# Will this change to a Trainium2 kernel pass its check?

The kernel runs 3 model parts in a row (amd135, samvit, qwen05) on the 8 cores of one Trainium2 chip. It is written with Tile and Bass and kept as a source tree under src/, which a build step joins into one file. The check builds it, runs it in the instruction-level simulator with the race detector on, and compares the outputs with a reference. The source before the change passes.

## The change

~~~diff
--- a/src/amd135/mlp.py
+++ b/src/amd135/mlp.py
@@ -21,6 +21,8 @@
     if j >= 2:
         pe.wait_ge(s.hid, 4 * r + j - 1)
         pe.wait_ge(s.hx, 16 * r + 16)
+    elif j == 1:
+        pe.wait_ge(s.x, 2 * r + 1)
     for side, place in enumerate((gate, up)):
         for c in range(6):
             n, at = place(r, c)
@@ -30,7 +32,7 @@
                 if c == 0:
                     pe.wait_ge(s.ld[n % 10], 32 * (n // 10 + 1))
             rows = (t.hT, t.hB)[j // 2][:, c]
-            last = pe.matmul(t.bank(2 * (j % 2) + side), rows, row(k, n, at + 512 * (j % 2), 512), start=c == 0, stop=c == 5)
+            last = pe.matmul(t.bank(2 - 2 * (j % 2) + side), rows, row(k, n, at + 512 * (j % 2), 512), start=c == 0, stop=c == 5)
         last.then_inc(s.gu, 1)
 def turn(k, r, j):
     t, s = k.t, k.s
@@ -46,7 +48,7 @@
         n, at = down(r, c)
         if side == 1 and c == 0:
             pe.wait_ge(s.ld[n % 10], 32 * (n // 10 + 1))
-        last = wide(pe, t.pair(2 * side), t.hidT[:, 8 * side + c], row(k, n, at, 768), c == 0, c == 7)
+        last = wide(pe, t.pair(1 + side), t.hidT[:, 8 * side + c], row(k, n, at, 768), c == 0, c == 7)
     if c1 == 8:
         last.then_inc(s.dn, 1)
 def act(k, r):
@@ -62,7 +64,7 @@
             if j == 2:
                 a.wait_ge(s.rx, 16 * r + 16)
             over = (t.stat[:, 1:2], t.rB[:])[j // 2]
-            a.activation(t.sg[:, j % 2], t.bank(2 * (j % 2)), ACT.Silu, scale=over).then_inc(s.sg, 1)
+            a.activation(t.sg[:, j % 2], t.bank(2 - 2 * (j % 2)), ACT.Silu, scale=over).then_inc(s.sg, 1)
         if j:
             a.wait_ge(s.th, 4 * r + j)
             dst = t.hidT[:, 4 * j - 4 : 4 * j].rearrange("p c n -> p (c n)")
@@ -75,6 +77,6 @@
         v.wait_ge(s.sg, 4 * r + j + 1)
         if 4 * r + j >= 2:
             v.wait_ge(s.th, 4 * r + j - 1)
-        up_, over = t.bank(2 * (j % 2) + 1), (t.stat[:, 1:2], t.rB[:])[j // 2]
+        up_, over = t.bank(3 - 2 * (j % 2)), (t.stat[:, 1:2], t.rB[:])[j // 2]
         v.scalar_tensor_tensor(t.hid[:, j % 2, 0:512], up_, over, t.sg[:, j % 2], ALU.mult, ALU.mult).then_inc(s.hid, 1)
 
--- a/src/amd135/qkv.py
+++ b/src/amd135/qkv.py
@@ -10,6 +10,8 @@
     for i, (first, pair) in enumerate(((WQ, 2), (WV, 1))):
         n, _ = narrow(r, first)
         pe.wait_ge(s.ld[n % 10], 32 * (n // 10 + 1))
+        if i:
+            pe.wait_ge(s.x, 2 * r)
         for c in range(6):
             last = wide(pe, t.pair(pair), t.hT[:, c], row(k, *narrow(r, first + c), 768), c == 0, c == 5)
             if i == 0 and c in (1, 4):
--- a/src/common/halves.py
+++ b/src/common/halves.py
@@ -15,14 +15,15 @@
     k.act.copy(t.po[:], t.pair(2)[:, 0:768]).then_inc(s.po, 1)
     k.pool.wait_ge(s.po, i + 1)
     sends.to_neighbour(k, [(t.pr[:], t.po[:], s.px, 16)], s.lpx)
-def residual(k, i, ready, more):
+def rows16(k, i):
     t, s, v = k.t, k.s, k.dve
     v.wait_ge(s.px, 16 * i + 16)
     v.tensor_tensor(t.x[:], t.x[:], t.pr[:], ALU.add).then_inc(s.xr, 1)
     v.wait_ge(s.dn, 2 * i + 2)
     v.wait_ge(s.xr, i + 1)
-    v.tensor_tensor(t.xb[:], t.x[:], t.pair(0)[:, 0:768], ALU.add).then_inc(s.xb, 1)
-    if more:
-        v.wait_ge(s.xb, ready)
-        v.tensor_tensor(t.x[:], t.x[:], t.pair(0)[:, 0:768], ALU.add).then_inc(s.x, 1)
+    v.tensor_tensor(t.xb[:], t.x[:], t.pair(1)[:, 0:768], ALU.add).then_inc(s.xb, 1)
+def residual(k, ready):
+    t, s = k.t, k.s
+    k.dve.wait_ge(s.xb, ready)
+    k.dve.tensor_tensor(t.x[:], t.x[:], t.pair(1)[:, 0:768], ALU.add).then_inc(s.x, 1)
 
--- a/src/common/norm.py
+++ b/src/common/norm.py
@@ -22,12 +22,12 @@
 def turn(k, n, ready):
     t, s = k.t, k.s
     if n:
-        warm(k, 3, 5)
+        warm(k, 6, 5)
     k.pe.wait_ge(s.xb, ready)
     for half in range(2):
         flips(k.pe, t.bank16(6 + half), t.xb, 3 * half, 3, t.eye[:, 0], 6).then_inc(s.tp, 1)
-    if n:
-        warm(k, 3, 2)
+    if n % 2:
+        warm(k, 5, 2)
 def layer(k, n, i, need, rows, gain, bias):
     t, s, v = k.t, k.s, k.dve
     v.wait_ge(*need)
--- a/src/common/out.py
+++ b/src/common/out.py
@@ -26,11 +26,13 @@
         last = wide(k.pe, t.pair(0), t.mixT[:, c], row(k, *place(c), 768), c == 0 and bias is None, c == 5)
     if part:
         last.then_inc(s.o, 1)
+def rows16(k, r):
+    t, s = k.t, k.s
+    k.dve.wait_ge(s.o, r + 1)
+    k.dve.tensor_tensor(t.xb[:], t.x[:], t.pair(0)[:, 0:768], ALU.add).then_inc(s.xb, 1)
 def residual(k, r, ready=0):
     t, s = k.t, k.s
     k.dve.wait_ge(s.o, r + 1)
-    if ready:
-        k.dve.tensor_tensor(t.xb[:], t.x[:], t.pair(0)[:, 0:768], ALU.add).then_inc(s.xb, 1)
-        k.dve.wait_ge(s.xb, ready)
+    k.dve.wait_ge(s.xb, ready)
     k.dve.tensor_tensor(t.x[:], t.x[:], t.pair(0)[:, 0:768], ALU.add).then_inc(s.x, 1)
 
--- a/src/samvit/mlp.py
+++ b/src/samvit/mlp.py
@@ -25,12 +25,12 @@
         pe.wait_ge(s.hx, 48)
     elif j == 0:
         pe.wait_ge(s.ht, 2 * NORM + 4)
-    wide(pe, t.pair(j % 2), bias(k, B_UP + j % 2), t.brow, True, False)
+    wide(pe, t.pair(1 - j % 2), bias(k, B_UP + j % 2), t.brow, True, False)
     for c in range(6):
         n, at = up(c, j % 2)
         if j == 0 and c % 4 == 0:
             pe.wait_ge(s.ld[n % 10], 32 * (n // 10 + 1))
-        last = wide(pe, t.pair(j % 2), (t.hT, t.hB)[j // 2][:, c], row(k, n, at, 768), False, c == 5)
+        last = wide(pe, t.pair(1 - j % 2), (t.hT, t.hB)[j // 2][:, c], row(k, n, at, 768), False, c == 5)
     last.then_inc(s.gu, 1)
 def turn(k, j):
     t, s = k.t, k.s
@@ -40,7 +40,7 @@
     flips(k.pe, t.bank16(6 + j % 2), t.hid[:, j % 2], 0, 6, t.eye[:, 0], 6).then_inc(s.th, 1)
 def product(k, side, c0, c1):
     t, s, pe = k.t, k.s, k.pe
-    pair = t.pair(2 * side)
+    pair = t.pair(1 + side)
     if side == 0 and c0 == 0:
         wide(pe, pair, bias(k, B_DOWN), t.brow, True, False)
     if side == 1:
@@ -59,7 +59,7 @@
         a.wait_ge(s.gu, GU0 + j + 1)
         if j >= 2:
             a.wait_ge(s.th, HID0 + j - 1)
-        a.activation(t.hid[:, j % 2], t.pair(j % 2)[:, 0:768], ACT.Gelu_apprx_tanh).then_inc(s.hid, 1)
+        a.activation(t.hid[:, j % 2], t.pair(1 - j % 2)[:, 0:768], ACT.Gelu_apprx_tanh).then_inc(s.hid, 1)
     a.preload_act_table_set(EXP_LOG)
 def dve(k):
     t, s, v = k.t, k.s, k.dve
--- a/src/schedule.py
+++ b/src/schedule.py
@@ -41,6 +41,8 @@
                 pe.warm(k, 5, 18)
                 k.act.preload_act_table_set(norm.EXP_LOG)
             norm.rms(k, 2 * r, consts.gain(k, 6 * r))
+            if r:
+                halves.residual(k, 2 * r)
             if r == 0:
                 consts.build_turns(k)
             qkv.products(k, r)
@@ -57,15 +59,16 @@
             out.turn(k, r, 1)
             out.turned(k, r, 1)
             out.product(k, r, 1, weight)
-            out.residual(k, r, 2 * r + 1)
+            out.rows16(k, r)
             gather.release(k, r)
             norm.rms(k, 2 * r + 1, consts.gain(k, 12 + 6 * r))
+            out.residual(k, r, 2 * r + 1)
             halves.swap_rows(k, r, True)
             if r == 1:
                 consts.build_later(k)
             mlp.emit(k, r)
             halves.send_part(k, r)
-            halves.residual(k, r, 2 * r + 2, r < LAYERS - 1)
+            halves.rows16(k, r)
         finish.hand_over(k, 2 * LAYERS)
         for sem, n in ((s.lk, 48 * LAYERS), (s.lv, 64 * LAYERS), (s.crl, 16 * LAYERS)):
             k.pool.wait_ge(sem, n)
@@ -95,7 +98,7 @@
         halves.swap_rows(k, sam_config.ROUND, False)
         sam_mlp.emit(k)
         halves.send_part(k, sam_config.ROUND)
-        halves.residual(k, sam_config.ROUND, 7, False)
+        halves.rows16(k, sam_config.ROUND)
         sam_finish.hand_over(k)
         k.sp.wait_ge(s.y0a, 32)
         for sem, n in ((s.lpk, 16), (s.lpv, 16), (s.ly0, 4), (s.ly1, 4), (s.lhx, 80), (s.lpx, 48)):
~~~

## Review

The change moves PSUM pairs in the MLPs and postpones the in-place update of t.x. Which files make up src/, so that each place touched by the change can be found?

~~~text
$ wc -l src/*
    1 src/NAME
   40 src/amd135/attend.py
   49 src/amd135/columns.py
   17 src/amd135/config.py
    7 src/amd135/finish.py
   46 src/amd135/gather.py
   79 src/amd135/mlp.py
   21 src/amd135/plan.py
   83 src/amd135/qkv.py
   52 src/amd135/scores.py
  206 src/build.py
  124 src/common/arena.py
  119 src/common/consts.py
   19 src/common/ctx.py
   13 src/common/exchange.py
   27 src/common/halves.py
   10 src/common/kinds.py
   52 src/common/norm.py
   35 src/common/out.py
   17 src/common/pe.py
   13 src/common/routes.py
   22 src/common/sends.py
   22 src/common/signals.py
   47 src/common/softmax.py
   20 src/common/stream.py
   42 src/feed.py
   20 src/main.py
   11 src/qwen05/begin.py
   22 src/qwen05/cache.py
    6 src/qwen05/config.py
   21 src/qwen05/finish.py
   47 src/qwen05/mix.py
   42 src/qwen05/mlp.py
   19 src/qwen05/norm.py
   33 src/qwen05/out.py
   22 src/qwen05/plan.py
   43 src/qwen05/qkv.py
   55 src/qwen05/scores.py
   86 src/samvit/attend.py
   12 src/samvit/config.py
   10 src/samvit/finish.py
   69 src/samvit/mlp.py
   19 src/samvit/plan.py
   42 src/samvit/qkv.py
   12 src/samvit/swap.py
  151 src/schedule.py
 1925 total
~~~

The listing gave 46 files, with src/schedule.py at 151 lines holding the order of emission. In what order do its lines 1 to 80 emit norm, residual, swap, MLP and query products for the first model?

~~~text
$ cat -n src/schedule.py | sed -n '1,80p'
1	from src import feed
2	from src.amd135 import attend, finish, gather, mlp, plan, qkv
3	from src.amd135.config import LAYERS
4	from src.common import consts, halves, norm, out, pe
5	from src.common.kinds import BF, CORES, P
6	from src.qwen05 import begin, cache
7	from src.qwen05 import config as q_config
8	from src.qwen05 import finish as q_finish
9	from src.qwen05 import mix as q_mix
10	from src.qwen05 import mlp as q_mlp
11	from src.qwen05 import norm as q_norm
12	from src.qwen05 import out as q_out
13	from src.qwen05 import qkv as q_qkv
14	from src.qwen05 import scores as q_scores
15	from src.samvit import attend as sam_attend
16	from src.samvit import config as sam_config
17	from src.samvit import finish as sam_finish
18	from src.samvit import mlp as sam_mlp
19	from src.samvit import plan as sam_plan
20	from src.samvit import qkv as sam_qkv
21	from src.samvit import swap
22	AMD135 = """knock ring kg vg kt eye mask maskw vecs cs csr x xb hT ra rb kr qr kT vA qT mE mL mT pT rs4 mix mixT sg hid hidT stat
23	xs brow hank turn mnew tabT vrow gains hank32 cs2 tq tabB kn hB rB pr po"""
24	SAMVIT = "knock ring eye vecs brow hank x xb hT kT vA qT mE mT pT rs4 mix mixT hid hidT stat lnst xs kp vp kn kpos xq hB pr po"
25	QWEN05 = """ring eye vecs turn ones ones32 mnew stat kpos xq pgh pgx yq qx qa qs qm qh qk qc qg qn vt ma mb mc nm d28 qw qwn rq qo mx
26	ph px pt pgt sq hq yp yb yo"""
27	def first_meeting(k):
28	    t, nc = k.t, k.nc
29	    nc.gpsimd.memset(t.knock[:], 0.0)
30	    with k.tc.collective(replica_groups=[list(range(CORES))], shared_outs=[t.knocks[:]], sems=1) as cc:
31	        inc = cc.remote_dma_broadcast_einops(t.knocks[:], t.knock[:], remote_sem=cc.sems[0], repeat="R p f -> S p R f")
32	        cc.wait_inc(cc.sems[0], inc, acquire=[t.knocks[:]], block_collective=True)
33	def amd135(k):
34	    s = k.s
35	    shared = [d[:, :, :] for d in (*k.keys_all[0].values(), *k.keys_all[1].values(), *k.values_all[0], *k.values_all[1])]
36	    tensors = k.used(AMD135) + shared
37	    with k.tc.tile_critical(done=k.ended(tensors, (s.ep, s.ea, s.ev, s.eg, s.es))):
38	        feed.early(k)
39	        for r in range(LAYERS):
40	            if r == 0:
41	                pe.warm(k, 5, 18)
42	                k.act.preload_act_table_set(norm.EXP_LOG)
43	            norm.rms(k, 2 * r, consts.gain(k, 6 * r))
44	            if r == 0:
45	                consts.build_turns(k)
46	            qkv.products(k, r)
47	            qkv.turns(k, r)
48	            qkv.leave(k, r)
49	            if r == 0:
50	                consts.build_masks(k)
51	            gather.keys_and_values(k, r)
52	            if r == 0:
53	                consts.spread_bias(k)
54	            attend.emit(k, r)
55	            weight = lambda c, r=r: plan.narrow(r, plan.WO + c)
56	            out.product(k, r, 0, weight)
57	            out.turn(k, r, 1)
58	            out.turned(k, r, 1)
59	            out.product(k, r, 1, weight)
60	            out.residual(k, r, 2 * r + 1)
61	            gather.release(k, r)
62	            norm.rms(k, 2 * r + 1, consts.gain(k, 12 + 6 * r))
63	            halves.swap_rows(k, r, True)
64	            if r == 1:
65	                consts.build_later(k)
66	            mlp.emit(k, r)
67	            halves.send_part(k, r)
68	            halves.residual(k, r, 2 * r + 2, r < LAYERS - 1)
69	        finish.hand_over(k, 2 * LAYERS)
70	        for sem, n in ((s.lk, 48 * LAYERS), (s.lv, 64 * LAYERS), (s.crl, 16 * LAYERS)):
71	            k.pool.wait_ge(sem, n)
72	        k.pool.wait_ge(s.lxa, 16)
73	        k.close((s.dn, 4), (s.po, 2), (s.xb, 4))
74	def samvit(k):
75	    s = k.s
76	    tensors = k.used(SAMVIT) + [k.y0_all[:, :, :], k.y1_all[:, :, :]]
77	    with k.tc.tile_critical(done=k.ended(tensors, (s.ep, s.ea, s.ev, s.eg, s.es))):
78	        feed.late(k)
79	        k.pe.wait_ge(s.xb, 4)
80	        norm.layer(k, sam_config.NORM, 0, (s.xa, 16), k.t.xs, sam_config.G_A, sam_config.B_A)
~~~

The listing showed src/amd135/mlp.py with 79 lines, and the change alters its banks. Which banks does each half-product write, and who reads them behind which waits?

~~~text
$ cat -n src/amd135/mlp.py | sed -n '1,79p'
1	from src.amd135.plan import down, gate, up
2	from src.common.kinds import ACT, ALU
3	from src.common.norm import EXP_LOG
4	from src.common.pe import flips, wide
5	from src.common.stream import row
6	UNITS = 4
7	def emit(k, r):
8	    for j in range(UNITS):
9	        gate_up(k, r, j)
10	        if j:
11	            turn(k, r, j - 1)
12	    product(k, r, 1, 0, 4)
13	    turn(k, r, UNITS - 1)
14	    product(k, r, 0, 0, 3)
15	    product(k, r, 1, 4, 8)
16	    product(k, r, 0, 3, 8)
17	    act(k, r)
18	    dve(k, r)
19	def gate_up(k, r, j):
20	    t, s, pe = k.t, k.s, k.pe
21	    if j >= 2:
22	        pe.wait_ge(s.hid, 4 * r + j - 1)
23	        pe.wait_ge(s.hx, 16 * r + 16)
24	    for side, place in enumerate((gate, up)):
25	        for c in range(6):
26	            n, at = place(r, c)
27	            if j == 0:
28	                if side == 0 and c % 3 == 0:
29	                    pe.wait_ge(s.ht, 4 * r + 3 + c // 3)
30	                if c == 0:
31	                    pe.wait_ge(s.ld[n % 10], 32 * (n // 10 + 1))
32	            rows = (t.hT, t.hB)[j // 2][:, c]
33	            last = pe.matmul(t.bank(2 * (j % 2) + side), rows, row(k, n, at + 512 * (j % 2), 512), start=c == 0, stop=c == 5)
34	        last.then_inc(s.gu, 1)
35	def turn(k, r, j):
36	    t, s = k.t, k.s
37	    k.pe.wait_ge(s.hid, 4 * r + j + 1)
38	    if j >= 2:
39	        k.pe.wait_ge(s.hT2, 4 * r + j - 1)
40	    flips(k.pe, t.bank16(6 + j % 2), t.hid[:, j % 2], 0, 4, t.eye[:, 0], 4).then_inc(s.th, 1)
41	def product(k, r, side, c0, c1):
42	    t, s, pe = k.t, k.s, k.pe
43	    if side == 1:
44	        pe.wait_ge(s.hT2, 4 * r + 3 + c0 // 4)
45	    for c in range(c0, c1):
46	        n, at = down(r, c)
47	        if side == 1 and c == 0:
48	            pe.wait_ge(s.ld[n % 10], 32 * (n // 10 + 1))
49	        last = wide(pe, t.pair(2 * side), t.hidT[:, 8 * side + c], row(k, n, at, 768), c == 0, c == 7)
50	    if c1 == 8:
51	        last.then_inc(s.dn, 1)
52	def act(k, r):
53	    t, s, a = k.t, k.s, k.act
54	    a.preload_act_table(ACT.Silu)
55	    a.wait_ge(s.rs, 2 * r + 2)
56	    a.wait_ge(s.hk, 8)
57	    for j in range(UNITS + 1):
58	        if j < UNITS:
59	            a.wait_ge(s.gu, 8 * r + 2 * j + 1)
60	            if 4 * r + j >= 2:
61	                a.wait_ge(s.hid, 4 * r + j - 1)
62	            if j == 2:
63	                a.wait_ge(s.rx, 16 * r + 16)
64	            over = (t.stat[:, 1:2], t.rB[:])[j // 2]
65	            a.activation(t.sg[:, j % 2], t.bank(2 * (j % 2)), ACT.Silu, scale=over).then_inc(s.sg, 1)
66	        if j:
67	            a.wait_ge(s.th, 4 * r + j)
68	            dst = t.hidT[:, 4 * j - 4 : 4 * j].rearrange("p c n -> p (c n)")
69	            a.copy(dst, t.bank16(6 + (j - 1) % 2)[:, 0:512]).then_inc(s.hT2, 1)
70	    a.preload_act_table_set(EXP_LOG)
71	def dve(k, r):
72	    t, s, v = k.t, k.s, k.dve
73	    for j in range(UNITS):
74	        v.wait_ge(s.gu, 8 * r + 2 * j + 2)
75	        v.wait_ge(s.sg, 4 * r + j + 1)
76	        if 4 * r + j >= 2:
77	            v.wait_ge(s.th, 4 * r + j - 1)
78	        up_, over = t.bank(2 * (j % 2) + 1), (t.stat[:, 1:2], t.rB[:])[j // 2]
79	        v.scalar_tensor_tensor(t.hid[:, j % 2, 0:512], up_, over, t.sg[:, j % 2], ALU.mult, ALU.mult).then_inc(s.hid, 1)
~~~

The listing showed src/amd135/qkv.py with 83 lines, and the change adds a wait on s.x there. Which pairs do its products write?

~~~text
$ cat -n src/amd135/qkv.py | sed -n '1,80p'
1	from src.amd135.plan import WK, WQ, WV, narrow
2	from src.common.kinds import ACT, ALU, P
3	from src.common.pe import flips, wide
4	from src.common.stream import row
5	PIECES = 3
6	def products(k, r):
7	    t, s, pe = k.t, k.s, k.pe
8	    pe.wait_ge(s.po, r)
9	    keys(k, r)
10	    for i, (first, pair) in enumerate(((WQ, 2), (WV, 1))):
11	        n, _ = narrow(r, first)
12	        pe.wait_ge(s.ld[n % 10], 32 * (n // 10 + 1))
13	        for c in range(6):
14	            last = wide(pe, t.pair(pair), t.hT[:, c], row(k, *narrow(r, first + c), 768), c == 0, c == 5)
15	            if i == 0 and c in (1, 4):
16	                keys_side(k, r, c // 3)
17	        last.then_inc(s.qkv, 1)
18	        if i == 0:
19	            keys_side(k, r, 2)
20	    queries_side(k, r)
21	def keys(k, r):
22	    t, s, pe = k.t, k.s, k.pe
23	    n, _ = narrow(r, WK)
24	    pe.wait_ge(s.ld[n % 10], 32 * (n // 10 + 1))
25	    for bank, c0, c1, done in ((1, 0, 256, s.k0), (0, 256, 768, s.qkv)):
26	        for c in range(6):
27	            if bank and c % 3 == 0:
28	                pe.wait_ge(s.ht, 4 * r + 1 + c // 3)
29	            rhs = row(k, *narrow(r, WK + c), 768)[:, c0:c1]
30	            last = pe.matmul(t.bank(bank)[:, 0 : c1 - c0], t.hT[:, c], rhs, start=c == 0, stop=c == 5)
31	        last.then_inc(done, 1)
32	def keys_side(k, r, g):
33	    t, s = k.t, k.s
34	    k.pe.wait_ge(s.kr, 4 * r + g + 1)
35	    if g == 2:
36	        k.pe.wait_ge(s.kt, 3 * r + 1)
37	    flips(k.pe, t.bank16(6 + g % 2), t.kr, 2 * g, 2, t.eye[:, 0]).then_inc(s.tk, 1)
38	def queries_side(k, r):
39	    t, s = k.t, k.s
40	    k.pe.wait_ge(s.kr, 4 * r + 4)
41	    k.pe.wait_ge(s.kt, 3 * r + 2)
42	    flips(k.pe, t.bank16(7), t.qr, 0, 6, t.eye[:, 0]).then_inc(s.tk, 1)
43	def turn(k, src, which, c0, c1, out, n):
44	    t, s, v = k.t, k.s, k.dve
45	    h = (c1 - c0) // 64
46	    quarter = lambda ap: ap.rearrange("p (h t e) -> p h t e", t=2, e=32)
47	    src, a, b = quarter(src), quarter(t.ra[:, c0:c1]), quarter(t.rb[:, c0:c1])
48	    cos = t.csr[:, 2 * which].unsqueeze(1).unsqueeze(1).broadcast_to([P, h, 2, 32])
49	    sin = t.csr[:, 2 * which + 1].unsqueeze(1).broadcast_to([P, h, 32])
50	    v.tensor_tensor(a, src, cos, ALU.mult)
51	    v.scalar_tensor_tensor(b[:, :, 0], src[:, :, 1], -1.0, sin, ALU.mult, ALU.mult)
52	    v.tensor_tensor(b[:, :, 1], src[:, :, 0], sin, ALU.mult).then_inc(s.rp, 1)
53	    v.wait_ge(s.rp, n + 1)
54	    v.tensor_tensor(out[:, c0:c1], t.ra[:, c0:c1], t.rb[:, c0:c1], ALU.add).then_inc(s.kr, 1)
55	def turns(k, r):
56	    t, s, v = k.t, k.s, k.dve
57	    v.wait_ge(s.rs, 2 * r + 1)
58	    v.tensor_scalar(t.csr[:], t.cs[:], t.stat[:, 1:2], None, ALU.mult).then_inc(s.cs, 1)
59	    v.wait_ge(s.k0, r + 1)
60	    v.wait_ge(s.cs, r + 1)
61	    for g in range(PIECES):
62	        if g == 1:
63	            v.wait_ge(s.qkv, 3 * r + 1)
64	        src = t.bank(0)[:, 256 * g - 256 : 256 * g] if g else t.bank(1)[:, 0:256]
65	        turn(k, src, 0, 256 * g, 256 * g + 256, t.kr, 4 * r + g)
66	    v.wait_ge(s.qkv, 3 * r + 2)
67	    v.wait_ge(s.kr, 4 * r + 3)
68	    turn(k, t.pair(2)[:, 0:768], 1, 0, 768, t.qr, 4 * r + 3)
69	    v.wait_ge(s.tk, 4 * r + 4)
70	    v.tensor_copy(t.qT[:].rearrange("p c n -> p (c n)"), t.bank16(7)[:, 0:768]).then_inc(s.qt, 1)
71	def leave(k, r):
72	    t, s, a = k.t, k.s, k.act
73	    a.wait_ge(s.rs, 2 * r + 1)
74	    if r:
75	        a.wait_ge(s.lk, 48 * r)
76	        a.wait_ge(s.lv, 64 * r)
77	    for g in range(PIECES):
78	        a.wait_ge(s.tk, 4 * r + g + 1)
79	        dst = t.kT[:, 2 * g : 2 * g + 2].rearrange("p c n -> p (c n)")
80	        a.copy(dst, t.bank16(6 + g % 2)[:, 0:256]).then_inc(s.kt, 1)
~~~

The listing showed src/common/halves.py with 27 lines, where residual is split by the change. What do swap_rows, send_part and residual read, write and wait for?

~~~text
$ cat -n src/common/halves.py | sed -n '1,27p'
1	from src.common import sends
2	from src.common.kinds import ALU
3	def swap_rows(k, i, rms):
4	    t, s = k.t, k.s
5	    flat = lambda ap: ap[:].rearrange("p c n -> p (c n)")
6	    jobs = [(flat(t.hB), flat(t.hT), s.hx, 16)]
7	    if rms:
8	        k.pool.wait_ge(s.rs, 2 * i + 2)
9	        jobs.append((t.rB[:], t.stat[:, 1:2], s.rx, 16))
10	    k.pool.wait_ge(s.ht, 4 * i + 4)
11	    sends.to_neighbour(k, jobs, s.lhx)
12	def send_part(k, i):
13	    t, s = k.t, k.s
14	    k.act.wait_ge(s.dn, 2 * i + 1)
15	    k.act.copy(t.po[:], t.pair(2)[:, 0:768]).then_inc(s.po, 1)
16	    k.pool.wait_ge(s.po, i + 1)
17	    sends.to_neighbour(k, [(t.pr[:], t.po[:], s.px, 16)], s.lpx)
18	def residual(k, i, ready, more):
19	    t, s, v = k.t, k.s, k.dve
20	    v.wait_ge(s.px, 16 * i + 16)
21	    v.tensor_tensor(t.x[:], t.x[:], t.pr[:], ALU.add).then_inc(s.xr, 1)
22	    v.wait_ge(s.dn, 2 * i + 2)
23	    v.wait_ge(s.xr, i + 1)
24	    v.tensor_tensor(t.xb[:], t.x[:], t.pair(0)[:, 0:768], ALU.add).then_inc(s.xb, 1)
25	    if more:
26	        v.wait_ge(s.xb, ready)
27	        v.tensor_tensor(t.x[:], t.x[:], t.pair(0)[:, 0:768], ALU.add).then_inc(s.x, 1)
~~~

The listing showed src/common/norm.py with 52 lines, where warm is retargeted to banks 5 and 6. What does each norm read, and when does it read t.x or t.xb?

~~~text
$ cat -n src/common/norm.py | sed -n '1,52p'
1	from src.common.kinds import ACT, ALU
2	from src.common.pe import flips, warm
3	EXP_LOG = "natural_log_exp_and_others"
4	def rms(k, n, gains):
5	    t, s = k.t, k.s
6	    k.act.wait_ge(s.xb, n)
7	    if n and n % 2 == 0:
8	        k.act.wait_ge(s.lpx, 8 * n)
9	    k.act.activation(t.ra[:], t.xb[:], ACT.Square, scale=768.0**-0.5, accum_out=t.stat[:, 0:1]).then_inc(s.ss, 1)
10	    k.act.wait_ge(s.ss, n + 1)
11	    root(k, n, t.stat[:, 0:1], t.stat[:, 1:2]).then_inc(s.rs, 1)
12	    turn(k, n, n)
13	    for half in range(2):
14	        k.dve.wait_ge(s.tp, 2 * n + half + 1)
15	        src = t.bank16(6 + half)[:, 0:384].rearrange("p (c n) -> p c n", c=3)
16	        k.dve.tensor_tensor(t.hT[:, 3 * half : 3 * half + 3], src, gains(3 * half, 3 * half + 3), ALU.mult).then_inc(s.ht, 1)
17	def root(k, n, mean, over, scale=1.0):
18	    t, s, a = k.t, k.s, k.act
19	    a.activation(over, mean, ACT.Ln, bias=t.stat[:, 3:4], scale=scale).then_inc(s.st3, 1)
20	    a.wait_ge(s.st3, n + 1)
21	    return a.activation(over, over, ACT.Exp, scale=-0.5)
22	def turn(k, n, ready):
23	    t, s = k.t, k.s
24	    if n:
25	        warm(k, 3, 5)
26	    k.pe.wait_ge(s.xb, ready)
27	    for half in range(2):
28	        flips(k.pe, t.bank16(6 + half), t.xb, 3 * half, 3, t.eye[:, 0], 6).then_inc(s.tp, 1)
29	    if n:
30	        warm(k, 3, 2)
31	def layer(k, n, i, need, rows, gain, bias):
32	    t, s, v = k.t, k.s, k.dve
33	    v.wait_ge(*need)
34	    st = t.lnst
35	    for half in range(2):
36	        last = v.bn_stats(st[:, 6 * half : 6 * half + 6], rows[:, 384 * half : 384 * half + 384])
37	    last.then_inc(s.bn, 1)
38	    v.wait_ge(s.bn, 2 * i + 1)
39	    v.bn_aggr(st[:, 12:14], st[:, 0:12]).then_inc(s.bn, 1)
40	    k.act.wait_ge(s.bn, 2 * i + 2)
41	    root(k, n, st[:, 13:14], st[:, 15:16]).then_inc(s.rs, 1)
42	    v.wait_ge(s.rs, n + 1)
43	    v.tensor_scalar(t.xb[:], rows[:], st[:, 12:13], st[:, 15:16], ALU.subtract, ALU.mult).then_inc(s.xb, 1)
44	    turn(k, n, n + 1)
45	    for c in range(6):
46	        if c % 3 == 0:
47	            v.wait_ge(s.tp, 2 * n + c // 3 + 1)
48	        src = t.bank16(6 + c // 3)[:, 128 * (c % 3) :][:, 0:128]
49	        g, b = t.vecs[:, gain + c : gain + c + 1], t.vecs[:, bias + c : bias + c + 1]
50	        last = v.tensor_scalar(t.hT[:, c], src, g, b, ALU.mult, ALU.add)
51	        if c % 3 == 2:
52	            last.then_inc(s.ht, 1)
~~~

The listing showed src/common/out.py with 35 lines, whose residual is split by the change. Which pairs and semaphores do product, turn and residual use?

~~~text
$ cat -n src/common/out.py | sed -n '1,35p'
1	from src.common.kinds import ALU
2	from src.common.pe import flips, wide
3	from src.common.stream import row
4	def turn(k, r, part):
5	    t, s = k.t, k.s
6	    k.pe.wait_ge(s.mi, 3 * r + 2 + part)
7	    if part:
8	        k.pe.wait_ge(s.tm, 4 * r + 2)
9	    first, count = ((0, 4), (4, 2))[part]
10	    flips(k.pe, t.bank16(2), t.mix, first, count, t.eye[:, 0]).then_inc(s.tm, 1)
11	def turned(k, r, part):
12	    t, s = k.t, k.s
13	    k.dve.wait_ge(s.tm, 4 * r + 2 * part + 1)
14	    first, count = ((0, 4), (4, 2))[part]
15	    dst = t.mixT[:, first : first + count].rearrange("p c n -> p (c n)")
16	    k.dve.tensor_copy(dst, t.bank16(2)[:, 0 : 128 * count]).then_inc(s.tm, 1)
17	def product(k, r, part, place, bias=None):
18	    t, s = k.t, k.s
19	    n, _ = place(0)
20	    k.pe.wait_ge(s.ld[n % 10], 32 * (n // 10 + 1))
21	    k.pe.wait_ge(s.tm, 4 * r + 2 * part + 2)
22	    first, count = ((0, 4), (4, 2))[part]
23	    for c in range(first, first + count):
24	        if c == 0 and bias is not None:
25	            wide(k.pe, t.pair(0), *bias, True, False)
26	        last = wide(k.pe, t.pair(0), t.mixT[:, c], row(k, *place(c), 768), c == 0 and bias is None, c == 5)
27	    if part:
28	        last.then_inc(s.o, 1)
29	def residual(k, r, ready=0):
30	    t, s = k.t, k.s
31	    k.dve.wait_ge(s.o, r + 1)
32	    if ready:
33	        k.dve.tensor_tensor(t.xb[:], t.x[:], t.pair(0)[:, 0:768], ALU.add).then_inc(s.xb, 1)
34	        k.dve.wait_ge(s.xb, ready)
35	    k.dve.tensor_tensor(t.x[:], t.x[:], t.pair(0)[:, 0:768], ALU.add).then_inc(s.x, 1)
~~~

Hazards named: bank 2 or 3 against attention readers, warm writes in banks 5 and 6 against attention readers, deferred t.x against its next reader, pair 0 against the first MLP products. The listing showed src/common/arena.py with 124 lines, likely the placement of tiles. How do lines 81 to 124 place banks and pairs?

~~~text
$ cat -n src/common/arena.py | sed -n '81,124p'
81	    ("ph", [7, 2], BF, "@pT+2496"),
82	    ("px", [7, 2], F32, "@pT+2560"),
83	    ("pt", [P], BF, "@pT+5952"),
84	    ("mx", [28], BF, "@pT+6464"),
85	    ("sq", [80], BF, "@pT+2624"),
86	    ("hq", [80], BF, "@pT+2816"),
87	    ("yp", [112], F32, "@pT+3008"),
88	    ("yb", [7, 16], BF, "@pT+3904"),
89	    ("yo", [896], BF, "@pT+4160"),
90	    ("tabA", [384], F32, "@hidT"),
91	    ("tabB", [512], F32, "@mix"),
92	    ("tq", [1], F32, "@mix+2048"),
93	    ("cs2", [2, 32], BF, None),
94	    ("knock", [16], BF, None),
95	    ("knocks", [8, 16], BF, None),
96	]
97	BANKS = 8
98	class Arena:
99	    def __init__(self, nc):
100	        size, at = {}, {}
101	        top = 0
102	        for name, shape, kind, place in ROWS:
103	            n = BYTES[kind]
104	            for d in shape:
105	                n *= d
106	            size[name] = n
107	            if place is None:
108	                at[name] = top
109	                top += -(-n // 64) * 64
110	            else:
111	                host, _, more = place[1:].partition("+")
112	                at[name] = at[host] + int(more or 0)
113	        base = -(-nc.sbuf_base // 64) * 64
114	        self.slab = nc.alloc_sbuf_tensor("arena", [P, top + base - nc.sbuf_base], mybir.dt.uint8)
115	        self.names = [row[0] for row in ROWS]
116	        for name, shape, kind, _ in ROWS:
117	            setattr(self, name, nc.alloc_sbuf_tensor_at(name, [P, *shape], kind, offset=base + at[name]))
118	        self.pairs = [nc.alloc_psum_tensor(f"pair{i}", [P, 1024], F32) for i in range(BANKS // 2)]
119	    def bank(self, i):
120	        return self.pairs[i // 2][:, 512 * (i % 2) : 512 * (i % 2) + 512]
121	    def bank16(self, i):
122	        return self.bank(i).bitcast(BF)
123	    def pair(self, i):
124	        return self.pairs[i]
~~~

The listing showed src/common/softmax.py with 47 lines. Which banks does it read or write, and on which semaphores does the tensor engine learn that they are free?

~~~text
$ cat -n src/common/softmax.py | sed -n '1,47p'
1	from src.common.kinds import ACT, ALU, P, X
2	from src.common.pe import add
3	RING = 3
4	KEPT = 4
5	def open_unit(k, n):
6	    if n >= RING:
7	        k.pe.wait_ge(k.s.mxf, n - RING + 1)
8	    return k.t.bank(n % RING)
9	def row_maxima(k, n, out, per=1):
10	    k.dve.wait_ge(k.s.mx, n + 1)
11	    src = k.t.bank(n % RING).rearrange("p (h c) -> p h c", h=per)
12	    k.dve.tensor_reduce(out, src, X, ALU.max, negate=True).then_inc(k.s.mxf, 1)
13	def column(t, g, a, hd, count):
14	    at = 64 * a + hd
15	    return t.mE[:, g, at : at + count]
16	def flip_maxima(k, bank, g, n):
17	    eye = k.t.eye[:].rearrange("p n f -> p (n f)")[:, 0:128]
18	    for at in range(0, n, 128):
19	        width = min(128, n - at)
20	        last = add(k.pe, bank[0:66, at : at + width], k.t.mE[:, g], eye[:, 0:width], start=at == 0, stop=True)
21	    return last
22	def add_maxima(k, out, a, r, mT, n, copies):
23	    half = slice(64 * a, 64 * a + 64)
24	    one = k.t.eye[half, 1, r : r + 1].broadcast_to([64, P])
25	    rows = mT[half].unsqueeze(1).broadcast_to([64, copies, n])
26	    add(k.pe, out.rearrange("p (u n) -> p u n", u=copies), one, rows)
27	def weights(k, m, n, at=0):
28	    t, s = k.t, k.s
29	    k.act.wait_ge(s.st, m + 1)
30	    if m >= KEPT:
31	        k.act.wait_ge(s.pvd, m - KEPT + 1)
32	    src = t.pair(2 + m % 2)[:].rearrange("p (a n) -> p a n", a=2)[:, :, 0 : 4 * n].rearrange("p a (h n) -> p a h n", n=n)
33	    out = t.pT[:, m % KEPT, :, 0 : 4 * (n + at)].rearrange("p a (h n) -> p a h n", n=n + at)[:, :, :, at:]
34	    k.act.activation(out, src, ACT.Exp).then_inc(s.ex, 1)
35	def open_columns(k, m):
36	    if m >= 2:
37	        k.pe.wait_ge(k.s.ex, m - 1)
38	    return k.t.pair(2 + m % 2)
39	def mixed(k, gi, g, done):
40	    t, s = k.t, k.s
41	    k.dve.wait_ge(s.pvd, done)
42	    src = t.bank(3)[:, 0:260].rearrange("p (h e) -> p h e", e=65)
43	    k.dve.reciprocal(t.rs4[:, g].unsqueeze(2), src[:, :, 64:65]).then_inc(s.rv, 1)
44	    k.dve.wait_ge(s.rv, gi + 1)
45	    out = t.mix[:, 256 * g : 256 * g + 256].rearrange("p (h e) -> p h e", e=64)
46	    over = t.rs4[:, g].unsqueeze(2).broadcast_to([P, 4, 64])
47	    k.dve.tensor_tensor(out, src[:, :, 0:64], over, ALU.mult).then_inc(s.mi, 1)
~~~

Softmax units lie in banks 0 to 2, columns in pairs 2 and 3. The change showed the SAM MLP using pair(j % 2) and pair(2 * side) before it. In what order are its products emitted and which waits protect the swapped pairs?

~~~text
$ cat -n src/samvit/mlp.py | sed -n '1,69p'
1	from src.common.kinds import ACT
2	from src.common.norm import EXP_LOG
3	from src.common.pe import flips, wide
4	from src.common.stream import row
5	from src.samvit.config import B_DOWN, B_UP, GU0, HID0, NORM
6	from src.samvit.plan import down, up
7	from src.samvit.qkv import bias
8	UNITS = 4
9	def emit(k):
10	    for j in range(UNITS):
11	        rise(k, j)
12	        if j:
13	            turn(k, j - 1)
14	    product(k, 1, 0, 6)
15	    turn(k, UNITS - 1)
16	    product(k, 0, 0, 3)
17	    product(k, 1, 6, 12)
18	    product(k, 0, 3, 12)
19	    act(k)
20	    dve(k)
21	def rise(k, j):
22	    t, s, pe = k.t, k.s, k.pe
23	    if j >= 2:
24	        pe.wait_ge(s.hid, HID0 + j - 1)
25	        pe.wait_ge(s.hx, 48)
26	    elif j == 0:
27	        pe.wait_ge(s.ht, 2 * NORM + 4)
28	    wide(pe, t.pair(j % 2), bias(k, B_UP + j % 2), t.brow, True, False)
29	    for c in range(6):
30	        n, at = up(c, j % 2)
31	        if j == 0 and c % 4 == 0:
32	            pe.wait_ge(s.ld[n % 10], 32 * (n // 10 + 1))
33	        last = wide(pe, t.pair(j % 2), (t.hT, t.hB)[j // 2][:, c], row(k, n, at, 768), False, c == 5)
34	    last.then_inc(s.gu, 1)
35	def turn(k, j):
36	    t, s = k.t, k.s
37	    k.pe.wait_ge(s.hid, HID0 + j + 1)
38	    if j >= 2:
39	        k.pe.wait_ge(s.hT2, HID0 + j - 1)
40	    flips(k.pe, t.bank16(6 + j % 2), t.hid[:, j % 2], 0, 6, t.eye[:, 0], 6).then_inc(s.th, 1)
41	def product(k, side, c0, c1):
42	    t, s, pe = k.t, k.s, k.pe
43	    pair = t.pair(2 * side)
44	    if side == 0 and c0 == 0:
45	        wide(pe, pair, bias(k, B_DOWN), t.brow, True, False)
46	    if side == 1:
47	        pe.wait_ge(s.hT2, HID0 + 3 + c0 // 6)
48	    for c in range(c0, c1):
49	        n, at = down(c)
50	        if side == 1 and c == 4:
51	            pe.wait_ge(s.ld[n % 10], 32 * (n // 10 + 1))
52	        last = wide(pe, pair, t.hidT[:, 12 * side + c], row(k, n, at, 768), side == 1 and c == 0, c == 11)
53	    if c1 == 12:
54	        last.then_inc(s.dn, 1)
55	def act(k):
56	    t, s, a = k.t, k.s, k.act
57	    a.preload_act_table(ACT.Gelu_apprx_tanh)
58	    for j in range(UNITS):
59	        a.wait_ge(s.gu, GU0 + j + 1)
60	        if j >= 2:
61	            a.wait_ge(s.th, HID0 + j - 1)
62	        a.activation(t.hid[:, j % 2], t.pair(j % 2)[:, 0:768], ACT.Gelu_apprx_tanh).then_inc(s.hid, 1)
63	    a.preload_act_table_set(EXP_LOG)
64	def dve(k):
65	    t, s, v = k.t, k.s, k.dve
66	    for j in range(UNITS):
67	        v.wait_ge(s.th, HID0 + j + 1)
68	        dst = t.hidT[:, 6 * j : 6 * j + 6].rearrange("p c n -> p (c n)")
69	        v.tensor_copy(dst, t.bank16(6 + j % 2)[:, 0:768]).then_inc(s.hT2, 1)
~~~

The listing showed src/amd135/columns.py with 49 lines. Do its values wait for s.ex of each column unit, so that warm may write banks 5 and 6 afterwards?

~~~text
$ cat -n src/amd135/columns.py | sed -n '1,49p'
1	from src.amd135.config import UNITS, first_unit
2	from src.common import softmax
3	from src.common.pe import add
4	HALVES = (slice(0, 64), slice(64, 128))
5	FIRST = (0, 0, 64, 96)
6	def scores(k, r, g, w):
7	    t, s, pe = k.t, k.s, k.pe
8	    m, n = 12 * r + 4 * g + w, 128 - 32 * w
9	    if w == 0:
10	        pe.wait_ge(s.kl, 6 * r + 2 * g + 2)
11	        pe.wait_ge(s.mxf, UNITS * r + first_unit("T", g) + 1)
12	    pair = softmax.open_columns(k, m)
13	    for hd in range(2):
14	        hp, base = 2 * g + hd, 2 * n * hd
15	        for u in range(2):
16	            for a, h in enumerate(HALVES):
17	                out = pair[:, 512 * a + base + u * n :][:, 0:n]
18	                kb = 2 * w + u
19	                add(pe, out, t.kt[h, hp, 128 * kb : 128 * kb + 128], t.qT[h, hp, 32 * w :], start=hd == 0 and u == 0)
20	        for a in range(2):
21	            out = pair[:, 512 * a + base :][:, 0 : 2 * n]
22	            softmax.add_maxima(k, out, a, hd, t.mT[:, g, 32 * w :], n, 2)
23	    for u in range(2):
24	        for a, h in enumerate(HALVES):
25	            out = pair[:, 512 * a :][:, 0 : 4 * n].rearrange("p (h u n) -> p h u n", h=2, u=2)[:, :, u, 0:32]
26	            one = t.eye[h, 1, 0:32].unsqueeze(1).broadcast_to([64, 2, 32])
27	            last = add(pe, out, t.maskw[h, u], one, stop=u == 1)
28	    last.then_inc(s.st, 1)
29	def values(k, r, g, w):
30	    t, s, pe = k.t, k.s, k.pe
31	    m, lo = 12 * r + 4 * g + w, FIRST[w]
32	    n = 128 - lo
33	    pe.wait_ge(s.ex, m + 1)
34	    if g == 0:
35	        pe.wait_ge(s.vf[r][w], 16)
36	    if w == 0:
37	        pe.wait_ge(s.va, r + 1)
38	        if 3 * r + g:
39	            pe.wait_ge(s.mi, 3 * r + g)
40	    for hd in range(2):
41	        for a in range(2):
42	            hl = 2 * hd + a
43	            v0 = 65 * (4 * g + hl)
44	            for u in range(2):
45	                at = (2 * hd + u) * n
46	                out = t.bank(3)[lo:128, 65 * hl : 65 * hl + 65]
47	                first, end = w == 0 and hl == 0 and u == 0, w == 3 and hl == 3 and u == 1
48	                last = add(pe, out, t.pT[:, m % 4, a, at : at + n], t.vg[:, 2 * w + u, v0 : v0 + 65], start=first, stop=end)
49	    last.then_inc(s.pvd, 1)
~~~

Column values wait for s.ex m+1, so warm in banks 5 and 6 follows these readers. Which lines in the whole of src name t.x, t.xb or the attributes k.t.x, so that a missed reader of the postponed t.x would show?

~~~text
$ grep -rnE '\bt\.(x|xb|pr|po)\b|LAYERS =|LAYERS,.*=' src
src/samvit/finish.py:5:    k.dve.tensor_copy(t.x[:], t.xs[:]).then_inc(s.x, 1)
src/samvit/finish.py:9:    sends.deal(k, t.xq[0:4], t.xb[:], s.hq, s.lhq)
src/samvit/finish.py:10:    sends.to_rank0(k, lambda r: k.y1_all[:, r], t.xb[:], s.y1a, s.ly1, 4)
src/schedule.py:94:        norm.layer(k, sam_config.NORM + 1, 1, (s.x, sam_config.X0 + 1), k.t.x, sam_config.G_M, sam_config.B_M)
src/common/norm.py:9:    k.act.activation(t.ra[:], t.xb[:], ACT.Square, scale=768.0**-0.5, accum_out=t.stat[:, 0:1]).then_inc(s.ss, 1)
src/common/norm.py:28:        flips(k.pe, t.bank16(6 + half), t.xb, 3 * half, 3, t.eye[:, 0], 6).then_inc(s.tp, 1)
src/common/norm.py:43:    v.tensor_scalar(t.xb[:], rows[:], st[:, 12:13], st[:, 15:16], ALU.subtract, ALU.mult).then_inc(s.xb, 1)
src/common/halves.py:15:    k.act.copy(t.po[:], t.pair(2)[:, 0:768]).then_inc(s.po, 1)
src/common/halves.py:17:    sends.to_neighbour(k, [(t.pr[:], t.po[:], s.px, 16)], s.lpx)
src/common/halves.py:21:    v.tensor_tensor(t.x[:], t.x[:], t.pr[:], ALU.add).then_inc(s.xr, 1)
src/common/halves.py:24:    v.tensor_tensor(t.xb[:], t.x[:], t.pair(0)[:, 0:768], ALU.add).then_inc(s.xb, 1)
src/common/halves.py:27:        v.tensor_tensor(t.x[:], t.x[:], t.pair(0)[:, 0:768], ALU.add).then_inc(s.x, 1)
src/common/consts.py:33:    nc.sync.dma_start(t.xb[:], x[k.me])
src/common/consts.py:43:    v.tensor_copy(t.x[:], t.xb[:])
src/common/out.py:33:        k.dve.tensor_tensor(t.xb[:], t.x[:], t.pair(0)[:, 0:768], ALU.add).then_inc(s.xb, 1)
src/common/out.py:35:    k.dve.tensor_tensor(t.x[:], t.x[:], t.pair(0)[:, 0:768], ALU.add).then_inc(s.x, 1)
src/amd135/config.py:1:LAYERS = 2
src/amd135/finish.py:7:    exchange.scatter_rows(k, t.xs[:], t.xb[:], s.xa, s.lxa)
~~~

The grep shows every t.x access on DVE: halves, out, norm.layer, finish and consts. No named hazard stayed open in the lines read. What result does the check give on the changed kernel?

## Verdict

1. The change swaps the pairs of both MLPs, moves the down sum from pair 0 to pair 1, postpones the f32 update of t.x until after the norm, and moves warm to banks 6 and 5.
2. Deferred output residual: DVE reads pair 0 while PE runs MLP unit 0 in banks 2 and 3. Unit 1 writes pair 0 behind s.x 2r+1. Bank 2 is free by s.tm 4r+4, bank 3 by s.mi through the turns.
3. Deferred MLP residual: DVE reads pair 1; keys use banks 1 and 0, queries pair 2, and the values wait for s.x 2. DVE needs just s.xb 2 there, so no cycle arises.
4. Counts: s.x goes 1, 2, 3 as before, then SAM 4 and 5. The grep shows every increment on DVE. The added wait for s.xb 0 in SAM is met at once.
5. t.x: every access is on DVE; out.rows16 follows s.o, which PE raises after s.x 2, and halves.rows16 follows s.gu of unit 1, raised after s.x 2r+1.
6. Down sum into pair 1 starts after s.hid of unit 3, so unit 2 was read; SAM is alike.
7. Warm, the heaviest risk: the Exp readers of banks 5 and 6 are covered by s.ex m+1 in the values; s.po 1; s.hT2 8 before norm 4. Norm 2 and 4 skip bank 5; at norm 2 ACT may still copy po from it.
8. SAM pair 1 is rewritten after s.xb 4. Nothing stays open.

Forecast: passes.

## The check

~~~text
tile_stack_amd135_samvit_qwen05.py: 44 modules, 1774 lines
Relative error of output 0 in the simulator: 5.973e-03
Relative error of output 1 in the simulator: 7.606e-03
Relative error of output 2 in the simulator: 8.269e-03
1 passed
~~~

## What the pass rests on

The check passed with errors of 5.973e-03, 7.606e-03 and 8.269e-03. Of the two added PE waits on s.x, the one in qkv comes after the keys_side calls, which already wait for s.kr from DVE work emitted after halves.residual. Does the kernel fail when the other wait, in gate_up of src/amd135/mlp.py, is removed?

In gate_up, unit 1 writes banks 0 and 1, which are pair 0, while out.residual on DVE still reads pair 0 to update t.x after the norm. The wait for s.x 2r+1 orders that read before the write. Without it, PE has waited for s.ht of the norm, which DVE raises before the residual; in layer 0 no later PE wait before unit 1 names work behind it. In layer 1 a wait in build_later likely still orders both. The race detector should report PE writing pair 0 against the DVE read in layer 0.

~~~diff
--- a/src/amd135/mlp.py
+++ b/src/amd135/mlp.py
@@ -21,8 +21,6 @@
     if j >= 2:
         pe.wait_ge(s.hid, 4 * r + j - 1)
         pe.wait_ge(s.hx, 16 * r + 16)
-    elif j == 1:
-        pe.wait_ge(s.x, 2 * r + 1)
     for side, place in enumerate((gate, up)):
         for c in range(6):
             n, at = place(r, c)
~~~

The build should succeed and the run should stop with a PSUM bank conflict on pair 0 in layer 0, between the PE matmul of gate_up unit 1 and the DVE tensor_tensor of out.residual.

~~~text
tile_stack_amd135_samvit_qwen05.py: 44 modules, 1772 lines
E   concourse.bass_interp.WorkerRaceCondition: Worker process crashed during simulation: 1 (exit code 1), 2 (exit code 1), 3 (exit code 1), 4 (exit code 1), 5 (exit code 1), 6 (exit code 1), 7 (exit code 1), 8 (exit code 1)
E   Worker 1 raised bass_rust.PsumBankConflict: PSUM bank conflict (core 0): PE WRITE(pair0) and the earlier DVE READ(pair0) both use PSUM bank 0, partitions 0-31, and nothing orders them: the earlier instruction is DVE instruction #63 and engine PE is only synchronized with DVE instructions through #62. Two engines may not access one 2048-byte PSUM bank within the same 32-partition quadrant at the same time, reads included and whether or not their bytes overlap (here partitions 0-127 on DVE and 0-127 on PE): the bank is one single-ported RAM per partition and the hardware does not arbitrate. On trn2 the NEFF runs to completion and NRT reports TRAINIUM_NC_ERROR_TYPE_PSUM_COLLISION (NRT_EXEC_COMPLETED_WITH_ERR, code 1004), a colliding read can return corrupted data and a colliding Activation or DVE write is mostly dropped; measured for every pairing of a PE write, an Activation read or write and a DVE read or write in one block, clean across quadrants and across banks. Order the two with a semaphore wait, or put them on different banks. (neuron-cc's scheduler fences such pairs, in a p
E   Prior Instruction I-1075 : DVE TensorTensor wait:S[xb]>=1 out=[dt.float32@timed_kernel/x_113_set:[[768, 128], [1, 768]]] in=[dt.float32@timed_kernel/x_113_set:[[768, 128], [1, 768]], dt.float32@pair0_set:[[1024, 128], [1, 768]]] op=AluOpType.add  update:S[x]++1 layer=timed_kernel
E   Current Instruction I-1480 :  PE Matmult out=[dt.float32@pair0_set:[[1024, 128], [1, 512]]] in=[dt.bfloat16@timed_kernel/ring_94_set+25088:[[61440, 128], [1, 512]], dt.bfloat16@timed_kernel/hT_115_set:[[768, 128], [1, 128]]] start_tensor_calc=True stop_tensor_calc=False tile_size=(128, 128) tile_position=(0, 0)  layer=timed_kernel
E   Prior READ AP: PhysicalAccessPattern(ap=[[1024, 128], [1, 768]], offset=0, dtype=dt.float32, dynamic_ap_info=None, memref='pair0', memsetref='pair0_set', shape_register=None, bass_ap=None)
E   Current WRITE AP: PhysicalAccessPattern(ap=[[1024, 128], [1, 512]], offset=0, dtype=dt.float32, dynamic_ap_info=None, memref='pair0', memsetref='pair0_set', shape_register=None, bass_ap=None)
E   Prior Instruction Traceback:
E     File "test_sim_stack_amd135_samvit_qwen05.py", line 1161, in test_tile_stack_amd135_samvit_qwen05
E       _rtest()
E     File "test_sim_stack_amd135_samvit_qwen05.py", line 867, in test_tile_stack_amd135_samvit_qwen05
E       _ret = tile_stack_amd135_samvit_qwen05_kernel(tc, ins, outs)
E     File "src/main.py:20, in tile_stack_amd135_samvit_qwen05_kernel
E       schedule__run(common_ctx__Ctx(tc, ins, outs))
E     File "src/schedule.py:142, in schedule__run
E       schedule__amd135(k)
E     File "src/schedule.py:65, in schedule__amd135
E       common_out__residual(k, r, 2 * r + 1)
E     File "src/common/out.py:37, in common_out__residual
E       k.dve.tensor_tensor(t.x[:], t.x[:], t.pair(0)[:, 0:768], common_kinds__ALU.add).then_inc(s.x, 1)
E   Current Instruction Traceback:
E     File "test_sim_stack_amd135_samvit_qwen05.py", line 1161, in test_tile_stack_amd135_samvit_qwen05
E       _rtest()
E     File "test_sim_stack_amd135_samvit_qwen05.py", line 867, in test_tile_stack_amd135_samvit_qwen05
E       _ret = tile_stack_amd135_samvit_qwen05_kernel(tc, ins, outs)
E     File "src/main.py:20, in tile_stack_amd135_samvit_qwen05_kernel
E       schedule__run(common_ctx__Ctx(tc, ins, outs))
E     File "src/schedule.py:142, in schedule__run
E       schedule__amd135(k)
E     File "src/schedule.py:69, in schedule__amd135
E       amd135_mlp__emit(k, r)
E     File "src/amd135/mlp.py:9, in amd135_mlp__emit
E       amd135_mlp__gate_up(k, r, j)
E     File "src/amd135/mlp.py:33, in amd135_mlp__gate_up
E       last = pe.matmul(t.bank(2 - 2 * (j % 2) + side), rows, common_stream__row(k, n, at + 512 * (j % 2), 512), start=c == 0, stop=c == 5)
E   (The other workers' errors are in this exception's `raised`, and on stderr.)
1 failed
~~~

## Why

In the changed src/amd135/mlp.py, gate_up unit 0 writes banks 2 and 3, so the postponed out.residual on DVE may still be reading pair 0. Unit 1 writes pair 0 behind the wait for s.x 2r+1, which that residual raises. The changed kernel passed. With this wait removed, the run failed on bank 0: nothing ordered DVE instruction #63, the residual waiting for xb 1, before the PE matmul, which was synchronized with DVE only through #62. The runs do not isolate the s.x wait in qkv.py, the MLP down sum in pair 1 or the warm banks.

In these runs, the MLP's first rewrite of pair 0 held where PE had waited for a DVE increment made at or after the residual's read, and failed where PE's synchronization ended one DVE instruction earlier.

Read before the verdict: src/schedule.py:1-80, src/amd135/mlp.py:1-79, src/amd135/qkv.py:1-80, src/common/halves.py:1-27, src/common/norm.py:1-52, src/common/out.py:1-35, src/common/arena.py:81-124, src/common/softmax.py:1-47, src/samvit/mlp.py:1-69, src/amd135/columns.py:1-49.
